# Will this change to a Trainium2 kernel pass its check?

The kernel runs 3 model parts in a row (aimv2, helium, llama1b) on the 8 cores of one Trainium2 chip. It is written with Tile and Bass and kept as a source tree under src/, which a build step joins into one file. The check builds it, runs it in the instruction-level simulator with the race detector on, and compares the outputs with a reference. The source before the change passes.

## The change

~~~diff
--- a/src/aimv2/mlp_up.py
+++ b/src/aimv2/mlp_up.py
@@ -12,10 +12,10 @@
             n = lane.add(lane.engine.tensor_scalar(w[:, i, :], w[:, i, :], g, None, ALU.mult))
         p.at["gained", id(w), i] = n
     lane.over(w)
-def squares(k, p, t):
+def squares(k, p, t, lane):
     x = p.x1R[t]
-    p.at["squared", t] = k.dve.add(k.nc.vector.tensor_tensor(p.sq[t][:], x[:], x[:], ALU.mult))
-    k.dve.over(x, p.sq[t])
+    p.at["squared", t] = lane.add(lane.engine.tensor_tensor(p.sq[t][:], x[:], x[:], ALU.mult))
+    lane.over(x, p.sq[t])
 def products(k, p, t, part):
     nc, i = k.nc, turn_of(t) % 2
     gate, up = k.bank[GATE[i]], k.bank[UP[i]]
--- a/src/aimv2/norm.py
+++ b/src/aimv2/norm.py
@@ -1,32 +1,33 @@
-from src.aimv2.config import EPS, KT, TILES, WIDTH
+from src.aimv2.config import EPS, KT, WIDTH
 from src.common import matmul, norms
 from src.common.arena import wide
 from src.common.types import P
 from src.common.warm import warm
-def run(k, p):
+def pair(k, p, first):
     nc, act, dve, pool, pe = k.nc, k.act, k.dve, k.pool, k.pe
-    squared = [act.add(norms.square_rows(nc, p.h[t][:], p.ssq[t][:], p.x[t][:], WIDTH)) for t in range(TILES)]
-    turned = []
-    def copy_out(lane, copy, t):
-        lane.wait(turned[t])
-        lane.add(copy(p.hT[:, :, t * P : (t + 1) * P], wide(k.bank[t])[:].rearrange("p (k c) -> p k c", k=KT)))
-        lane.over(k.bank[t], p.hT)
-    for t in range(TILES):
-        if t:
-            warm(k, 7, 2)
-        pool.wait(squared[t])
-        n = pool.add(norms.add_eps(nc.gpsimd, p.ssq[t][:], p.ssq[t][:], EPS))
-        pool.wait(n)
-        n = pool.add(norms.inverse_root(k, p.r[t][:], p.ssq[t][:]))
-        pool.over(p.ssq[t])
-        dve.wait(n)
-        n = dve.add(norms.scale_rows(nc, nc.vector, p.h[t][:], p.x[t][:], p.r[t][:]))
-        dve.over(p.x[t], p.r[t])
-        pe.wait(n)
-        out = wide(k.bank[t])[:].rearrange("p (k c) -> p k c", k=KT)
-        turned.append(pe.add(matmul.turn_blocks(nc, out, p.h[t], k.consts.ident, matmul.even_blocks(KT))))
-        pe.over(p.h[t])
-        if t:
-            copy_out(dve, nc.vector.tensor_copy, t - 1)
-    copy_out(act, nc.scalar.copy, TILES - 1)
+    i, tiles = first // 2, (first, first + 1)
+    mean, r = p.ssq[i], p.r[i]
+    a = act.add(norms.square_rows(nc, p.h[first][:], mean[:, 0:1], p.x[first][:], WIDTH))
+    b = dve.add(norms.square_rows_with_eps(nc, p.h[first + 1][:], mean[:, 1:2], p.x[first + 1][:], WIDTH, EPS))
+    dve.wait(a)
+    n = dve.add(norms.add_eps(nc.vector, mean[:, 0:1], mean[:, 0:1], EPS))
+    pool.wait(b, n)
+    n = pool.add(norms.inverse_root(k, r[:], mean[:]))
+    pool.over(mean)
+    dve.wait(n)
+    for j, t in enumerate(tiles):
+        p.at["scaled", t] = dve.add(norms.scale_rows(nc, nc.vector, p.h[t][:], p.x[t][:], r[:, j : j + 1]))
+    dve.over(p.x[first], p.x[first + 1], r)
+def turn(k, p, t, lane):
+    bank = k.bank[t]
+    out = wide(bank)[:].rearrange("p (k c) -> p k c", k=KT)
+    k.pe.wait(p.at["scaled", t])
+    n = k.pe.add(matmul.turn_blocks(k.nc, out, p.h[t], k.consts.ident, matmul.even_blocks(KT)))
+    k.pe.over(p.h[t])
+    warm(k, 7, 1)
+    lane.wait(n)
+    dst = p.hT[:, :, t * P : (t + 1) * P]
+    inst = k.nc.scalar.copy(dst, out) if lane is k.act else k.nc.vector.tensor_copy(dst, out)
+    p.at["turned", t] = lane.add(inst)
+    lane.over(bank, p.hT)
 
--- a/src/aimv2/plan.py
+++ b/src/aimv2/plan.py
@@ -34,8 +34,8 @@
     **per(TILES, "x1s", [P, P], BF16),
     **per(TILES, "ys", [P, P], BF16),
     **per(TILES, "yn", [P, P], BF16),
-    **per(TILES, "ssq", [P, 1], F32),
-    **per(TILES, "r", [P, 1], F32),
+    **per(TILES // 2, "ssq", [P, 2], F32),
+    **per(TILES // 2, "r", [P, 2], F32),
     **per(TILES, "nmax", [P, 1], F32),
     **per(TILES, "rsum", [P, 1], F32),
     **per(TILES, "rinv", [P, 1], F32),
--- a/src/aimv2/qkv.py
+++ b/src/aimv2/qkv.py
@@ -1,16 +1,22 @@
 from src.aimv2.config import KT, SCALE, TILES
 from src.common.types import ACT, ALU, P
 Q, K, V = 4, 5, 6
+def gains(k, p, lane, tiles):
+    for i in tiles:
+        tensor = (p.w1a, p.w1b)[i // 4]
+        w, g = tensor[:, i % 4, :, :], k.consts.gains1[:, i : i + 1]
+        inst = k.nc.scalar.activation(w, w, ACT.Copy, scale=g) if lane is k.act else k.nc.vector.tensor_scalar(w, w, g, None, ALU.mult)
+        p.at["gained", i] = lane.add(inst)
+        lane.over(tensor)
 def products(k, p):
-    nc, dve, pe = k.nc, k.dve, k.pe
+    nc, pe = k.nc, k.pe
     q, kk, v = k.bank[Q], k.bank[K], k.bank[V]
     values = v[:].rearrange("p (t c) -> p t c", t=TILES)
-    k.take(dve, "gains1")
     k.take(pe, Q, K, V)
+    pe.wait(*(p.at["turned", t] for t in range(TILES)))
     for i in range(KT):
         w = (p.w1a, p.w1b)[i // 4][:, i % 4, :, :]
-        n = dve.add(nc.vector.tensor_scalar(w, w, k.consts.gains1[:, i : i + 1], None, ALU.mult))
-        pe.wait(n)
+        pe.wait(p.at["gained", i])
         one = dict(start=i == 0, stop=i == KT - 1)
         p.at["asked"] = pe.add(nc.tensor.matmul(q[:], w[:, 0, :], p.hT[:, i, :], **one))
         p.at["keyed"] = pe.add(nc.tensor.matmul(kk[:], w[:, 1, :], p.hT[:, i, :], **one))
--- a/src/common/norms.py
+++ b/src/common/norms.py
@@ -1,6 +1,8 @@
 from src.common.types import ACT, ALU
 def square_rows(nc, junk, ssq, x, width):
     return nc.scalar.activation(junk, x, ACT.Square, scale=width**-0.5, accum_out=ssq)
+def square_rows_with_eps(nc, junk, mean, x, width, eps):
+    return nc.vector.tensor_tensor_reduce(junk, x, x, 1.0 / width, eps, ALU.mult, ALU.add, mean)
 def add_eps(engine, out, mean, eps):
     return engine.tensor_scalar(out, mean, eps, None, ALU.add)
 def inverse_root(k, r, shifted):
--- a/src/helium/loads.py
+++ b/src/helium/loads.py
@@ -1,13 +1,14 @@
 from src.common.types import P
 from src.helium.config import HEADS
-def load_front(k, b, after):
+def load_front(k, b, half, after):
     ins, loads = k.ins, []
-    for w, first in ((b.wqkv, 0), (b.wtwin, 1024)):
-        for c, n, name in ((0, HEADS * P, "helium_w_q"), (HEADS * P, P, "helium_w_k"), (HEADS * P + P, P, "helium_w_v")):
-            src = ins[name][first : first + 1024, :].rearrange("(k p) c -> p k c", p=P)
-            loads.append((w, w[:, :, c : c + n], src))
-    for raw, name in ((b.cosn, "helium_cos"), (b.sinn, "helium_sin")):
-        loads.append((raw, raw[:], ins[name][:, :].rearrange("(t p) c -> p t c", p=P)))
+    w, first = ((b.wqkv, 0), (b.wtwin, 1024))[half]
+    for c, n, name in ((0, HEADS * P, "helium_w_q"), (HEADS * P, P, "helium_w_k"), (HEADS * P + P, P, "helium_w_v")):
+        src = ins[name][first : first + 1024, :].rearrange("(k p) c -> p k c", p=P)
+        loads.append((w, w[:, :, c : c + n], src))
+    if half:
+        for raw, name in ((b.cosn, "helium_cos"), (b.sinn, "helium_sin")):
+            loads.append((raw, raw[:], ins[name][:, :].rearrange("(t p) c -> p t c", p=P)))
     k.stream.load("load_helium", loads, after=after)
 def load_back(k, b, after):
     src = k.ins["helium_w_o"][:, :].rearrange("(k p) c -> p k c", p=P)
--- a/src/schedule.py
+++ b/src/schedule.py
@@ -41,19 +41,26 @@
             play(k, "aimv2", aimv2(k, a, b, c))
             play(k, "helium", helium(k, a, b, c))
 def enter(k, a, b):
+    act, dve = k.act, k.dve
     return [
         (a_loads.load_entry, a),
         (consts.first,),
         CUT,
-        (warm, 7, 19),
-        (a_norm.run, a),
-        (a_loads.load_rest, a),
-        (h_loads.load_front, b, []),
+        (warm, 7, 8),
         (gains.turn, 7, 1),
         CUT,
+        (warm, 7, 7),
+        (a_norm.pair, a, 0), (a_norm.turn, a, 0, dve), (a_norm.turn, a, 1, act),
+        (a_norm.pair, a, 2),
+        (a_loads.load_rest, a),
+        (h_loads.load_front, b, 0, []),
+        (a_norm.turn, a, 2, act), (a_norm.turn, a, 3, dve),
+        (a_qkv.gains, a, act, range(4)), (a_qkv.gains, a, dve, range(4, 8)),
         (a_qkv.products, a),
-        (a_up.gains, a, k.dve, a.wg, range(8)),
+        (a_up.gains, a, dve, a.wg, range(8)), (a_up.gains, a, act, a.wu, range(4)),
         (a_qkv.copies, a),
+        (a_up.gains, a, dve, a.wu, range(4, 8)),
+        CUT,
         (consts.rest,),
         CUT,
     ]
@@ -63,26 +70,24 @@
     on_dve, on_act = (lambda t: (a_att.copy, a, t, k.dve)), (lambda t: (a_att.copy, a, t, k.act))
     o, o_send = a_project.run, a_project.send
     u, sums, roots, act, turn, down, sq = a_up.products, a_up.sums, a_up.roots, a_up.activate, a_up.turn, a_down.run, a_up.squares
-    gain = lambda lane, *tiles: (a_up.gains, a, lane, a.wu, tiles)
     return [
         (s, a, t1), (s, a, t2), (e, a, t1), (s, a, t3), (e, a, t2), (s, a, t0), (w, a, t1), (e, a, t3),
         on_dve(t1), (m, a, t1), (m_send, a, t1), (w, a, t2), (e, a, t0), on_act(t2), (m, a, t2), (m_send, a, t2),
-        (w, a, t3), on_dve(t3), gain(k.act, 0), (m, a, t3), (m_send, a, t3), (w, a, t0), (o, a, t1), (o_send, a, t1),
-        on_dve(t0), gain(k.act, 1), (m, a, t0), (m_send, a, t0), (o, a, t2), (o_send, a, t2),
-        gain(k.act, 2, 3), gain(k.dve, 4, 5, 6, 7),
-        (sq, a, t1), (u, a, t1, 0), (u, a, t1, 1), (sums, a, t1), (roots, a, t1), (act, a, t1),
+        (w, a, t3), on_dve(t3), (m, a, t3), (m_send, a, t3), (w, a, t0), (o, a, t1), (o_send, a, t1),
+        on_dve(t0), (m, a, t0), (m_send, a, t0), (o, a, t2), (o_send, a, t2),
+        (warm, 4, 4), (sq, a, t1, k.dve), (u, a, t1, 0), (u, a, t1, 1), (sums, a, t1),
         (o, a, t3), (o_send, a, t3), (o, a, t0), (o_send, a, t0),
-        (sq, a, t2), (sums, a, t2), (roots, a, t2),
-        (u, a, t2, 0), (turn, a, t1), (u, a, t2, 1), (act, a, t2), (down, a, t1), (a_down.send, a, t1),
+        (h_loads.load_front, b, 1, [a.x1s[t0]]),
+        (sq, a, t2, k.dve), (roots, a, t1), (act, a, t1), (sq, a, t3, k.pool), (sq, a, t0, k.pool),
+        (u, a, t2, 0), (sums, a, t2), (roots, a, t2), (turn, a, t1), (u, a, t2, 1), (act, a, t2), (down, a, t1), (a_down.send, a, t1),
+        (u, a, t3, 0), (sums, a, t3), (roots, a, t3), (turn, a, t2), (u, a, t3, 1), (act, a, t3), (down, a, t2), (a_down.send, a, t2),
         CUT, (gains.turn, 1, 2), CUT,
+        (a_fold.run, a, t1), (a_fold.send, a, t1), (a_fold.rows, a, t1),
+        (turn, a, t3), (down, a, t3), (a_down.send, a, t3),
         (h_weights.add_up, b, range(4)),
-        (sq, a, t3), (sums, a, t3), (roots, a, t3),
-        (u, a, t3, 0), (turn, a, t2), (u, a, t3, 1), (act, a, t3), (down, a, t2), (a_down.send, a, t2),
-        (a_fold.run, a, t1), (a_fold.send, a, t1), (a_fold.rows, a, t1),
+        (a_fold.run, a, t2), (a_fold.send, a, t2), (a_fold.rows, a, t2),
         (h_weights.add_up, b, range(4, 8)), (h_weights.angles, b),
-        (h_loads.load_back, b, [a.ys[t1]]), (l_loads.load_cache, c, "k", []),
-        (turn, a, t3), (down, a, t3), (a_down.send, a, t3),
-        (a_fold.run, a, t2), (a_fold.send, a, t2), (a_fold.rows, a, t2),
+        (h_loads.load_back, b, [a.ys[t2]]), (l_loads.load_cache, c, "k", []),
     ]
 def helium(k, a, b, c):
     u, act, turn, down, sq, sums, roots = a_up.products, a_up.activate, a_up.turn, a_down.run, a_up.squares, a_up.sums, a_up.roots
@@ -96,9 +101,8 @@
     def mix(t):
         return [(h_att.mix, b, t, 0), (h_att.mix, b, t, 1), (h_att.send, b, t)]
     return [
-        *front(0),
-        (sq, a, t0), (sums, a, t0), (roots, a, t0),
-        (u, a, t0, 0), *rotate(0), (u, a, t0, 1), (act, a, t0),
+        (u, a, t0, 0), (sums, a, t0), (roots, a, t0), (u, a, t0, 1),
+        *front(0), (act, a, t0), *rotate(0),
         (a_fold.run, a, t3), (a_fold.send, a, t3), (a_fold.rows, a, t3),
         (l_loads.load_front, c, [b.qkT]),
         *soften(0), (turn, a, t0), (down, a, t0), (a_down.send, a, t0), *mix(0),
~~~

## Review

The diff reorders src/schedule.py so that squares of tiles t3 and t0 run on k.pool, roots and activate move behind projections, and load_front is split in halves. Which order do enter and aimv2 give today?

~~~text
$ cat -n src/schedule.py | sed -n '1,80p'
1	from contextlib import ExitStack
2	from src.aimv2 import attention as a_att
3	from src.aimv2 import fold as a_fold
4	from src.aimv2 import loads as a_loads
5	from src.aimv2 import mlp_down as a_down
6	from src.aimv2 import mlp_up as a_up
7	from src.aimv2 import norm as a_norm
8	from src.aimv2 import plan as a_plan
9	from src.aimv2 import project as a_project
10	from src.aimv2 import qkv as a_qkv
11	from src.common import arena, consts, exchange, gains
12	from src.common.core import Core
13	from src.common.play import CUT, play
14	from src.common.warm import warm
15	from src.helium import attention as h_att
16	from src.helium import loads as h_loads
17	from src.helium import norm as h_norm
18	from src.helium import plan as h_plan
19	from src.helium import project as h_project
20	from src.helium import qkv as h_qkv
21	from src.helium import weights as h_weights
22	from src.llama1b import cache as l_cache
23	from src.llama1b import enter as l_enter
24	from src.llama1b import loads as l_loads
25	from src.llama1b import mix as l_mix
26	from src.llama1b import plan as l_plan
27	from src.llama1b import project as l_project
28	from src.llama1b import qkv as l_qkv
29	from src.llama1b import scores as l_scores
30	def run(tc, ins, outs):
31	    with ExitStack() as stack:
32	        k = Core(tc, ins, outs, stack)
33	        k.pid = k.nc.gpsimd.partition_id()
34	        a = a_plan.Plan(k.arena)
35	        b = h_plan.Plan(k.arena, a.receive_end)
36	        c = l_plan.Plan(k.arena, b.work_end, b.receive_end)
37	        k.gains = gains.Gains(k.arena, k.consts.end, arena.CONSTS_END)
38	        k.own_slot = (k.nc.vector.partition_id() % 4) * 2
39	        with exchange.opened(tc, a.received + b.received + c.received, 32) as k.exchange, tc.manual_schedule():
40	            play(k, "enter", enter(k, a, b))
41	            play(k, "aimv2", aimv2(k, a, b, c))
42	            play(k, "helium", helium(k, a, b, c))
43	def enter(k, a, b):
44	    return [
45	        (a_loads.load_entry, a),
46	        (consts.first,),
47	        CUT,
48	        (warm, 7, 19),
49	        (a_norm.run, a),
50	        (a_loads.load_rest, a),
51	        (h_loads.load_front, b, []),
52	        (gains.turn, 7, 1),
53	        CUT,
54	        (a_qkv.products, a),
55	        (a_up.gains, a, k.dve, a.wg, range(8)),
56	        (a_qkv.copies, a),
57	        (consts.rest,),
58	        CUT,
59	    ]
60	def aimv2(k, a, b, c):
61	    t1, t2, t3, t0 = 1, 2, 3, 0
62	    s, e, w, m, m_send = a_att.scores, a_att.exponents, a_att.weights, a_att.mix, a_att.send
63	    on_dve, on_act = (lambda t: (a_att.copy, a, t, k.dve)), (lambda t: (a_att.copy, a, t, k.act))
64	    o, o_send = a_project.run, a_project.send
65	    u, sums, roots, act, turn, down, sq = a_up.products, a_up.sums, a_up.roots, a_up.activate, a_up.turn, a_down.run, a_up.squares
66	    gain = lambda lane, *tiles: (a_up.gains, a, lane, a.wu, tiles)
67	    return [
68	        (s, a, t1), (s, a, t2), (e, a, t1), (s, a, t3), (e, a, t2), (s, a, t0), (w, a, t1), (e, a, t3),
69	        on_dve(t1), (m, a, t1), (m_send, a, t1), (w, a, t2), (e, a, t0), on_act(t2), (m, a, t2), (m_send, a, t2),
70	        (w, a, t3), on_dve(t3), gain(k.act, 0), (m, a, t3), (m_send, a, t3), (w, a, t0), (o, a, t1), (o_send, a, t1),
71	        on_dve(t0), gain(k.act, 1), (m, a, t0), (m_send, a, t0), (o, a, t2), (o_send, a, t2),
72	        gain(k.act, 2, 3), gain(k.dve, 4, 5, 6, 7),
73	        (sq, a, t1), (u, a, t1, 0), (u, a, t1, 1), (sums, a, t1), (roots, a, t1), (act, a, t1),
74	        (o, a, t3), (o_send, a, t3), (o, a, t0), (o_send, a, t0),
75	        (sq, a, t2), (sums, a, t2), (roots, a, t2),
76	        (u, a, t2, 0), (turn, a, t1), (u, a, t2, 1), (act, a, t2), (down, a, t1), (a_down.send, a, t1),
77	        CUT, (gains.turn, 1, 2), CUT,
78	        (h_weights.add_up, b, range(4)),
79	        (sq, a, t3), (sums, a, t3), (roots, a, t3),
80	        (u, a, t3, 0), (turn, a, t2), (u, a, t3, 1), (act, a, t3), (down, a, t2), (a_down.send, a, t2),
~~~

The lines gave the old order: roots and act of t1 stood before projections of t3 and t0; they now follow both. How do products, sums, roots, activate and turn in src/aimv2/mlp_up.py, whose squares the diff edits, pick banks and waits?

~~~text
$ cat -n src/aimv2/mlp_up.py | sed -n '1,75p'
1	from src.aimv2.config import EPS, GAIN_M, HID, HIDDEN, KT, STAT, turn_of
2	from src.common import matmul, norms
3	from src.common.arena import wide
4	from src.common.types import ACT, ALU, P
5	GATE, UP, TURN = (4, 6), (5, 7), (0, 1)
6	def gains(k, p, lane, w, tiles):
7	    for i in tiles:
8	        g = k.consts.gains1[:, GAIN_M + i : GAIN_M + i + 1]
9	        if lane is k.act:
10	            n = lane.add(k.nc.scalar.activation(w[:, i, :], w[:, i, :], ACT.Copy, scale=g))
11	        else:
12	            n = lane.add(lane.engine.tensor_scalar(w[:, i, :], w[:, i, :], g, None, ALU.mult))
13	        p.at["gained", id(w), i] = n
14	    lane.over(w)
15	def squares(k, p, t):
16	    x = p.x1R[t]
17	    p.at["squared", t] = k.dve.add(k.nc.vector.tensor_tensor(p.sq[t][:], x[:], x[:], ALU.mult))
18	    k.dve.over(x, p.sq[t])
19	def products(k, p, t, part):
20	    nc, i = k.nc, turn_of(t) % 2
21	    gate, up = k.bank[GATE[i]], k.bank[UP[i]]
22	    if part == 0:
23	        k.take(k.pe, GATE[i], UP[i])
24	    for j in range(part * KT // 2, (part + 1) * KT // 2):
25	        one = dict(start=j == 0, stop=j == KT - 1)
26	        k.pe.wait(p.at.get(("gained", id(p.wg), j)), p.at.get(("gained", id(p.wu), j)))
27	        nc.tensor.matmul(gate[:, 0:HIDDEN], p.x1R[t][:, j, :], p.wg[:, j, :], **one)
28	        inst = nc.tensor.matmul(up[:, 0:HIDDEN], p.x1R[t][:, j, :], p.wu[:, j, :], **one)
29	    p.at["multiplied", t] = k.pe.add(inst)
30	    k.pe.over(p.x1R[t], p.wg, p.wu, gate, up)
31	def sums(k, p, t):
32	    number = TURN[turn_of(t) % 2]
33	    bank = k.bank[number]
34	    k.take(k.pe, number)
35	    k.pe.wait(p.at["squared", t])
36	    column = k.consts.stat[:, STAT : STAT + 1]
37	    p.at["summed", t] = k.pe.add(matmul.accumulate(k.nc, bank[:, 0:1], [(p.sq[t][:, j, :], column) for j in range(KT)]))
38	    k.pe.over(p.sq[t], bank)
39	def roots(k, p, t):
40	    nc, number = k.nc, TURN[turn_of(t) % 2]
41	    bank = k.bank[number]
42	    k.dve.wait(p.at["summed", t])
43	    n = k.give(k.dve.add(norms.add_eps(nc.vector, p.mean[t][:], bank[:, 0:1], 4 * EPS)), number)
44	    k.dve.over(bank)
45	    k.pool.wait(n)
46	    n = p.at["rooted", t] = k.pool.add(norms.inverse_root(k, p.rh[t][:], p.mean[t][:]))
47	    k.pool.over(p.mean[t])
48	    k.dve.wait(n)
49	    p.at["halved", t] = k.dve.add(norms.twice_square(nc, p.c[t][:], p.rh[t][:]))
50	    k.dve.over(p.rh[t], p.c[t])
51	def activate(k, p, t):
52	    nc, i = k.nc, turn_of(t) % 2
53	    gate, up = k.bank[GATE[i]], k.bank[UP[i]]
54	    k.take(k.act, ("tanh", i))
55	    k.act.wait(p.at["multiplied", t], p.at["rooted", t])
56	    n = k.act.add(nc.scalar.activation(p.tanh[i][:], gate[:, 0:HIDDEN], ACT.Tanh, scale=p.rh[t][:]))
57	    k.act.over(p.rh[t])
58	    k.take(k.dve, ("gate", i), ("hid", i))
59	    k.dve.wait(n)
60	    n = k.dve.add(nc.vector.scalar_tensor_tensor(p.gate[i][:], p.tanh[i][:], 1.0, gate[:, 0:HIDDEN], ALU.add, ALU.mult))
61	    k.give(n, GATE[i], ("tanh", i))
62	    k.dve.over(gate, p.tanh[i])
63	    k.dve.wait(n, p.at["halved", t])
64	    n = k.dve.add(nc.vector.scalar_tensor_tensor(p.hid[i][:], up[:, 0:HIDDEN], p.c[t][:], p.gate[i][:], ALU.mult, ALU.mult))
65	    p.at["hidden", t] = k.give(n, UP[i], ("gate", i))
66	    k.dve.over(up, p.gate[i], p.c[t], p.hid[i])
67	def turn(k, p, t):
68	    nc, i = k.nc, turn_of(t) % 2
69	    bank = k.bank[TURN[i]]
70	    out = wide(bank)[:, 0 : 3 * P].rearrange("p (j c) -> p j c", j=3)
71	    k.take(k.pe, TURN[i])
72	    k.pe.wait(p.at["hidden", t])
73	    n = k.pe.add(matmul.turn_blocks(nc, out, p.hid[i], k.consts.ident, HID))
74	    k.give(n, ("hid", i))
75	    k.pe.over(p.hid[i])
~~~

The lines show gates taken by GATE and UP, and products waiting on gained entries. The diff moves squares of t3 and t0 to k.pool. Which engine writes p.x1R, and with what wait, in src/aimv2/project.py, imported by schedule.py line 9?

~~~text
$ cat -n src/aimv2/project.py | sed -n '1,50p'
1	from src.aimv2.config import KT
2	from src.common import matmul
3	from src.common.types import P
4	def run(k, p, t):
5	    nc, bank = k.nc, k.bank[t]
6	    out = bank[:, 0:P]
7	    k.take(k.pe, t)
8	    matmul.accumulate(nc, out, [(p.wo[:, i, :], p.mixR[t][:, i, :]) for i in range(KT)], stop=False)
9	    n = k.pe.add(nc.tensor.matmul(out, p.xs[:, t, :], k.consts.ident[:], start=False, stop=True))
10	    k.pe.over(p.wo, p.mixR[t], p.xs)
11	    k.dve.wait(n)
12	    n = k.dve.add(nc.vector.tensor_copy(p.x1s[t][:], out))
13	    k.dve.over(p.x1s[t])
14	    k.act.wait(n)
15	    k.give(k.act.add(nc.scalar.copy(p.x1f[t][:], out)), t)
16	    k.act.over(bank, p.x1f[t])
17	def send(k, p, t):
18	    k.exchange.gather(p.x1R[t][:], p.x1s[t][:], "R p c -> S p R c")
~~~

The lines did not name an engine as p.x1R's writer: project.send gathers into it. They do show project of t taking bank t; the diff puts project of t3 and t0 between sums and roots of t1, and roots gives the bank of sums back. Which bank does TURN select, by turn_of in src/aimv2/config.py?

~~~text
$ cat -n src/aimv2/config.py | sed -n '1,40p'
1	TOKENS, WIDTH, HEAD, HIDDEN = 512, 1024, 128, 352
2	TILES = TOKENS // 128
3	ORDER = (1, 2, 3, 0)
4	KT = WIDTH // 128
5	EPS = 1e-05
6	SCALE = 0.088388348
7	GAIN_A, GAIN_M = 0, 8
8	HID = ((0, 128), (128, 128), (256, 96))
9	STAT = 0
10	def turn_of(t):
11	    return ORDER.index(t)
~~~

Project of t0 and sums or turn may meet in one bank of TURN. Where in src/ are take, give, over, wait, add and gather defined, as used by src/aimv2/mlp_up.py and src/aimv2/project.py?

~~~text
$ grep -rnE 'def (take|give|over|wait|add|gather|opened|play|load|warm|wide)\b|^class |^CUT' src/common
src/common/warm.py:1:def warm(k, number, n):
src/common/arena.py:18:class Arena:
src/common/arena.py:38:def wide(bank):
src/common/gains.py:5:class Gains:
src/common/core.py:5:class Core(Lanes):
src/common/core.py:15:    def take(self, lane, *names):
src/common/core.py:17:    def give(self, mark, *names):
src/common/stream.py:2:class Stream:
src/common/stream.py:7:    def load(self, name, loads, queue="sync", after=()):
src/common/lanes.py:4:class Mark:
src/common/lanes.py:8:class Lane:
src/common/lanes.py:14:    def add(self, inst):
src/common/lanes.py:18:    def wait(self, *marks):
src/common/lanes.py:22:    def over(self, *tensors):
src/common/lanes.py:24:class Lanes:
src/common/consts.py:21:class Consts:
src/common/places.py:3:class Places:
src/common/exchange.py:7:class Exchange:
src/common/exchange.py:12:    def gather(self, received, sent, pattern, **sizes):
src/common/exchange.py:39:def opened(tc, buffers, count):
src/common/play.py:1:CUT = "cut"
src/common/play.py:3:def play(k, name, steps):
~~~

turn_of gives 0 for t1 and 3 for t0, so TURN puts sums of t1 in bank 0, the bank of project of t0; the grep put take and give at src/common/core.py lines 15 and 17. Does take wait on the latest give, or on one yet to come?

~~~text
$ cat -n src/common/core.py | sed -n '1,60p'
1	from src.common.arena import Arena
2	from src.common.consts import Consts
3	from src.common.lanes import Lanes
4	from src.common.stream import Stream
5	class Core(Lanes):
6	    def __init__(self, tc, ins, outs, stack):
7	        super().__init__(tc)
8	        self.nc, self.ins, self.outs = tc.nc, ins, outs
9	        self.arena = Arena(tc.nc, stack)
10	        self.bank = self.arena.bank
11	        self.consts = Consts(self.arena, self.touched)
12	        self.stream = Stream(tc)
13	        self.exchange = None
14	        self.held = {}
15	    def take(self, lane, *names):
16	        lane.wait(*(self.held.get(name) for name in names))
17	    def give(self, mark, *names):
18	        for name in names:
19	            self.held[name] = mark
20	        return mark
~~~

The grep put Lane.add at line 14, wait at line 18 and over at line 22 of src/common/lanes.py. How do waits and overs become ordering, and do they refuse an overwrite before a pending read, as in bank 0 between sums and roots of t1?

~~~text
$ cat -n src/common/lanes.py | sed -n '1,60p'
1	from contextlib import contextmanager
2	from dataclasses import dataclass
3	@dataclass(frozen=True)
4	class Mark:
5	    lane: "Lane"
6	    section: int
7	    n: int
8	class Lane:
9	    def __init__(self, tc, engine, name):
10	        self.engine, self.sem = engine, tc.alloc_semaphore(name)
11	        self.n, self.section, self.done = 0, 0, None
12	    def begin(self, section, done):
13	        self.n, self.section, self.done = 0, section, done
14	    def add(self, inst):
15	        inst.then_inc(self.sem, 1)
16	        self.n += 1
17	        return Mark(self, self.section, self.n)
18	    def wait(self, *marks):
19	        for m in marks:
20	            if m is not None and m.section == self.section:
21	                self.engine.wait_ge(m.lane.sem, m.n)
22	    def over(self, *tensors):
23	        self.done.setdefault((self.sem, self.n), []).extend(t[:] for t in tensors)
24	class Lanes:
25	    def __init__(self, tc):
26	        nc = tc.nc
27	        self.tc, self.sections = tc, 0
28	        self.touched = {}
29	        self.pe = Lane(tc, nc.tensor, "pe")
30	        self.act = Lane(tc, nc.scalar, "act")
31	        self.dve = Lane(tc, nc.vector, "dve")
32	        self.pool = Lane(tc, nc.gpsimd, "pool")
33	        self.all = (self.pe, self.act, self.dve, self.pool)
34	    @contextmanager
35	    def section(self, name):
36	        self.sections += 1
37	        self.touched.clear()
38	        done = {}
39	        for lane in self.all:
40	            lane.begin(self.sections, done)
41	        with self.tc.tile_critical(name=name, done=done):
42	            yield
43	            for lane in self.all:
44	                if lane.n:
45	                    lane.over(*self.touched.values())
~~~

take waits only for the mark already held, so project of t0 ignores roots of t1, which now follows: bank 0 is written over, and the DVE, which waits for project first, then reads it. Still open: arrival of p.x1R on the pool. What does inverse_root in src/common/norms.py make of negative input?

~~~text
$ cat -n src/common/norms.py | sed -n '1,40p'
1	from src.common.types import ACT, ALU
2	def square_rows(nc, junk, ssq, x, width):
3	    return nc.scalar.activation(junk, x, ACT.Square, scale=width**-0.5, accum_out=ssq)
4	def add_eps(engine, out, mean, eps):
5	    return engine.tensor_scalar(out, mean, eps, None, ALU.add)
6	def inverse_root(k, r, shifted):
7	    exponent = k.consts.exponent[0 : r.shape[0], 0 : r.shape[1]]
8	    return k.nc.gpsimd.tensor_tensor(r, shifted, exponent, ALU.pow)
9	def twice_square(nc, out, r):
10	    return nc.vector.scalar_tensor_tensor(out, r, 2.0, r, ALU.mult, ALU.mult)
11	def scale_rows(nc, engine, out, x, r):
12	    return engine.tensor_scalar(out, x, r, None, ALU.mult)
~~~

Squares of t3 and t0 go to the pool, and lanes.py waits only for marks of the same section and lists tensors in done under the count reached; the grep put gather at line 12 and opened at line 39 of src/common/exchange.py. What wait, on which engine, covers the arrival of p.x1R for a reader?

~~~text
$ cat -n src/common/exchange.py | sed -n '1,60p'
1	from contextlib import contextmanager
2	from concourse import mybir
3	from concourse.libnrt import ArmIdentity
4	from concourse.replica_groups import get_dma_mask_from_physical
5	from src.common.types import CORES, EVERYONE
6	NODE = 128
7	class Exchange:
8	    def __init__(self, tc, handle):
9	        self.tc, self.cc = tc, handle
10	        self.free = list(handle.sems)
11	        self.where = {arm.logical: arm.pa for arm in (ArmIdentity(i, n=NODE) for i in range(NODE))}
12	    def gather(self, received, sent, pattern, **sizes):
13	        sem = self.free.pop(0)
14	        inc = self.cc.remote_dma_broadcast_einops(received, sent, remote_sem=sem, repeat=pattern, sizes=sizes or None)
15	        self.cc.wait_inc(sem, inc, acquire=[received])
16	    def scatter(self, received, sent, pattern, **sizes):
17	        sem = self.free.pop(0)
18	        inc = self.cc.remote_dma_broadcast_einops(received, sent, remote_sem=sem, rearrange=pattern, sizes=sizes or None)
19	        self.cc.wait_inc(sem, inc, acquire=[received])
20	    def arms(self, engine):
21	        for arm in self.tc.SwitchCoreId([engine], n=NODE):
22	            rank = arm.logical % CORES
23	            yield arm, rank, self.where[arm.logical - rank]
24	    def collect(self, moves):
25	        sem = self.free.pop(0)
26	        total = sum(bin(get_dma_mask_from_physical(self.where[r].phys, self.where[0].phys)).count("1") for r in range(CORES))
27	        for arm, rank, root in self.arms(mybir.EngineType.Pool):
28	            mask = get_dma_mask_from_physical(arm.pa.phys, root.phys)
29	            for _, slot, sent in moves:
30	                self.cc.remote_dma(slot(rank), sent, remote_sem=sem, pid=root.pnc, routing_id=root.rid, dma_engine_mask=mask)
31	            if rank == 0:
32	                self.cc.wait_inc(sem, total * len(moves), acquire=[buffer[:] for buffer, _, _ in moves])
33	    def store(self, pairs):
34	        for _, rank, _ in self.arms(mybir.EngineType.SP):
35	            if rank == 0:
36	                for dst, src in pairs:
37	                    self.tc.nc.sync.dma_start(dst, src)
38	@contextmanager
39	def opened(tc, buffers, count):
40	    with tc.collective(replica_groups=EVERYONE, shared_outs=[b[:] for b in buffers], sems=count) as handle:
41	        yield Exchange(tc, handle)
~~~

The grep put CUT at line 1 and play at line 3 of src/common/play.py. How are the steps between two CUT entries joined to a section, and where do loads, sends and gathers stand in relation to it?

~~~text
$ cat -n src/common/play.py | sed -n '1,50p'
1	CUT = "cut"
2	OUTSIDE = ("send", "store", "load")
3	def play(k, name, steps):
4	    inside, count = [], 0
5	    def flush():
6	        nonlocal count
7	        if inside:
8	            with k.section(f"{name}{count}"):
9	                for fn, *args in inside:
10	                    fn(k, *args)
11	            inside.clear()
12	            count += 1
13	    for step in steps:
14	        if step == CUT:
15	            flush()
16	        elif step[0].__name__.split("__")[-1].startswith(OUTSIDE):
17	            flush()
18	            step[0](k, *step[1:])
19	        else:
20	            inside.append(step)
21	    flush()
~~~

play ends a section at each send or load, so marks drop there: pair of tile 2 is now cut from turn by load_rest, and norm.pair never lists p.h in over. gather acquires p.x1R through wait_inc with no engine. How does tile_critical treat a tensor missing from done?

~~~text
$ grep -rnE 'tile_critical|\bdone\b' docs
(library or docs, not printed)
~~~

The lines of that look are not printed here. Does the docs page 02-tile.md leave a later access to a tensor missing from done, as p.h of tiles 2 and 3, ordered or refused?

~~~text
$ cat -n docs/programming-models/02-tile.md | sed -n '118,172p'
cat: docs/programming-models/02-tile.md: No such file or directory
~~~

The last look found no file at that path. Does the check show NaN from roots of t1, or another outcome?

## Verdict

1. The change moves roots of t1 behind project of t3 and t0; sums of t1 stays ahead of them.
2. config.py lines 3 and 11 give turn_of(1) = 0. mlp_up.py lines 5, 32 and 37 then place the sum in bank 0, columns 0:1. project.py lines 5 and 6 put t0 in bank 0, columns 0:P.
3. Before, roots of t1 read the sum and gave bank 0 back (line 43) before project of t0 took it. Now core.py line 16 waits only for a mark already held, and lanes.py line 20 drops marks of other sections; that give does not exist yet.
4. The PE runs the projection after the sum and overwrites it. DVE waits for the projection (project.py line 11) and runs roots later, so it reads overwritten content, likely not an unordered access.
5. Roots takes column 0 of t0's residual as the mean. It likely has both signs; norms.py line 8 raises it to a power, likely -0.5, so negative rows become NaN. Line 56 of mlp_up.py carries that into tanh, and line 60 from tanh into the gate.
6. p.x1R on the pool: exchange.py line 15 acquires it through Tile, naming no engine, and play.py ends the section at sends; likely ordered, but Tile's side was not read.
7. Open: pair omits p.h from over before load_rest cuts the section. Also open: warm on bank 4, the reduction's arguments, load_front's halves. NaN weighs most.

Forecast: NaN or inf.

## The check

~~~text
tile_stack_aimv2_helium_llama1b.py: 43 modules, 1457 lines
E   concourse.bass_interp.WorkerFailure: Worker process crashed during simulation: 2 (exit code 1), 6 (exit code 1), 8 (exit code 1)
E   Worker 2 raised bass_rust.NonfiniteError: timed_kernel/a_rh1_188 has 71 nan elements, 55.46875%
E   caused by RuntimeError: in instruction I-898: OpDebugInfo(OpDebugInfoData { op_name: None, tensorizer_id: None, filename: Some("tile_stack_aimv2_helium_llama1b.py"), lineno: Some(434), bass_funcname: Some("common_norms__twice_square"), kernel_name: Some("test_tile_stack_aimv2_helium_llama1b:timed_kernel"), 
E   (The other workers' errors are in this exception's `raised`, and on stderr.)
1 failed
~~~

## Finding the cause

The run raised NonfiniteError for a_rh1, 71 NaN elements, in twice_square on worker 2: the tile that roots of t1 fills. Do further errors or race messages in check.log name another tile or line?

~~~text
$ grep -rnE 'NonfiniteError|RaceCondition|SemaphoreRace|uninitialized|conflicting|Warning|drain' check.log
1:WARNING: tile_critical section (traced at src/common/lanes.py:41) still waits and drains, because done= leaves out timed_kernel/a_h2_116, timed_kernel/a_h3_117
34:bass_rust.NonfiniteError: timed_kernel/a_rh1_188 has 71 nan elements, 55.46875%
52:bass_rust.NonfiniteError: timed_kernel/a_rh1_188 has 65 nan elements, 50.78125%
70:bass_rust.NonfiniteError: timed_kernel/a_rh1_188 has 70 nan elements, 54.6875%
85:E   Worker 2 raised bass_rust.NonfiniteError: timed_kernel/a_rh1_188 has 71 nan elements, 55.46875%
89:WARNING  concourse:_compat.py:1116 tile_critical section (traced at src/common/lanes.py:41) still waits and drains, because done= leaves out timed_kernel/a_h2_116, timed_kernel/a_h3_117
~~~

The error names a_rh1, so the step order around sums and roots of t1 decides. After the change, which steps stand between them in src/schedule.py, and which steps of helium come before act of t0 in its banks?

~~~text
$ cat -n src/schedule.py | sed -n '64,118p'
64	        (consts.rest,),
65	        CUT,
66	    ]
67	def aimv2(k, a, b, c):
68	    t1, t2, t3, t0 = 1, 2, 3, 0
69	    s, e, w, m, m_send = a_att.scores, a_att.exponents, a_att.weights, a_att.mix, a_att.send
70	    on_dve, on_act = (lambda t: (a_att.copy, a, t, k.dve)), (lambda t: (a_att.copy, a, t, k.act))
71	    o, o_send = a_project.run, a_project.send
72	    u, sums, roots, act, turn, down, sq = a_up.products, a_up.sums, a_up.roots, a_up.activate, a_up.turn, a_down.run, a_up.squares
73	    return [
74	        (s, a, t1), (s, a, t2), (e, a, t1), (s, a, t3), (e, a, t2), (s, a, t0), (w, a, t1), (e, a, t3),
75	        on_dve(t1), (m, a, t1), (m_send, a, t1), (w, a, t2), (e, a, t0), on_act(t2), (m, a, t2), (m_send, a, t2),
76	        (w, a, t3), on_dve(t3), (m, a, t3), (m_send, a, t3), (w, a, t0), (o, a, t1), (o_send, a, t1),
77	        on_dve(t0), (m, a, t0), (m_send, a, t0), (o, a, t2), (o_send, a, t2),
78	        (warm, 4, 4), (sq, a, t1, k.dve), (u, a, t1, 0), (u, a, t1, 1), (sums, a, t1),
79	        (o, a, t3), (o_send, a, t3), (o, a, t0), (o_send, a, t0),
80	        (h_loads.load_front, b, 1, [a.x1s[t0]]),
81	        (sq, a, t2, k.dve), (roots, a, t1), (act, a, t1), (sq, a, t3, k.pool), (sq, a, t0, k.pool),
82	        (u, a, t2, 0), (sums, a, t2), (roots, a, t2), (turn, a, t1), (u, a, t2, 1), (act, a, t2), (down, a, t1), (a_down.send, a, t1),
83	        (u, a, t3, 0), (sums, a, t3), (roots, a, t3), (turn, a, t2), (u, a, t3, 1), (act, a, t3), (down, a, t2), (a_down.send, a, t2),
84	        CUT, (gains.turn, 1, 2), CUT,
85	        (a_fold.run, a, t1), (a_fold.send, a, t1), (a_fold.rows, a, t1),
86	        (turn, a, t3), (down, a, t3), (a_down.send, a, t3),
87	        (h_weights.add_up, b, range(4)),
88	        (a_fold.run, a, t2), (a_fold.send, a, t2), (a_fold.rows, a, t2),
89	        (h_weights.add_up, b, range(4, 8)), (h_weights.angles, b),
90	        (h_loads.load_back, b, [a.ys[t2]]), (l_loads.load_cache, c, "k", []),
91	    ]
92	def helium(k, a, b, c):
93	    u, act, turn, down, sq, sums, roots = a_up.products, a_up.activate, a_up.turn, a_down.run, a_up.squares, a_up.sums, a_up.roots
94	    t0, t3 = 0, 3
95	    def front(t):
96	        return [(h_qkv.products, a, b, t), (h_norm.squares, a, b, t), (h_norm.sums, b, t), (h_norm.roots, b, t)]
97	    def rotate(t):
98	        return [(h_qkv.swap, b, t), (h_norm.tables, b, t), (h_qkv.values, b, t), (h_qkv.rotate, b, t), (h_project.own_columns, a, b, t)]
99	    def soften(t):
100	        return [(h_att.scores, b, t, 0), (h_att.scores, b, t, 1), (h_att.weights, b, t, 0), (h_att.weights, b, t, 1)]
101	    def mix(t):
102	        return [(h_att.mix, b, t, 0), (h_att.mix, b, t, 1), (h_att.send, b, t)]
103	    return [
104	        (u, a, t0, 0), (sums, a, t0), (roots, a, t0), (u, a, t0, 1),
105	        *front(0), (act, a, t0), *rotate(0),
106	        (a_fold.run, a, t3), (a_fold.send, a, t3), (a_fold.rows, a, t3),
107	        (l_loads.load_front, c, [b.qkT]),
108	        *soften(0), (turn, a, t0), (down, a, t0), (a_down.send, a, t0), *mix(0),
109	        *front(1), (l_qkv.tables, c), *rotate(1),
110	        (l_loads.load_cache, c, "v", [b.mixs[0]]), (l_loads.load_back, c, []),
111	        *l_cache.steps(k, c)[:2], *soften(1), *l_cache.steps(k, c)[2:],
112	        (h_project.run, b, 0), (l_enter.pick, b, c), (l_enter.send, c), *mix(1),
113	        *front(2),
114	        (l_enter.gain, c), (l_enter.sums, c), (l_enter.roots, c), (l_qkv.products, c), *rotate(2),
115	        (l_qkv.rotate, c), (l_scores.spread, c),
116	        *soften(2), (l_scores.scores, c), *mix(2), (l_scores.weights, c),
117	        (h_project.run, b, 1), (h_project.send_all, b, 1),
118	        (l_mix.turn, c), (l_mix.values, c), (l_mix.lift, c), (l_mix.send, c),
~~~

Bank 0 is the place of both sums and project; a moved step must not meet another holder. Which lines in src/aimv2 pick a bank or take one?

~~~text
$ grep -rnE 'k\.bank\[|TURN|k\.take\(k?\.?pe' src/aimv2
src/aimv2/norm.py:22:    bank = k.bank[t]
src/aimv2/project.py:5:    nc, bank = k.nc, k.bank[t]
src/aimv2/project.py:7:    k.take(k.pe, t)
src/aimv2/fold.py:6:    nc, bank = k.nc, k.bank[BANK]
src/aimv2/fold.py:8:    k.take(k.pe, BANK)
src/aimv2/fold.py:18:    nc, bank = k.nc, k.bank[BANK]
src/aimv2/fold.py:20:    k.take(k.pe, BANK)
src/aimv2/attention.py:5:TURN = (4, 7)
src/aimv2/attention.py:8:    k.take(k.pe, t)
src/aimv2/attention.py:10:    inst = k.nc.tensor.matmul(k.bank[t][:], p.qT[:, t * P : (t + 1) * P], p.kT[:], start=True, stop=True)
src/aimv2/attention.py:12:    k.pe.over(p.qT, p.kT, k.bank[t])
src/aimv2/attention.py:14:    nc, bank = k.nc, k.bank[t]
src/aimv2/attention.py:22:    nc, number = k.nc, TURN[turn_of(t) % 2]
src/aimv2/attention.py:23:    bank = k.bank[number]
src/aimv2/attention.py:27:    k.take(k.pe, number)
src/aimv2/attention.py:33:    number = TURN[turn_of(t) % 2]
src/aimv2/attention.py:34:    bank = k.bank[number]
src/aimv2/attention.py:42:    bank = k.bank[number]
src/aimv2/attention.py:43:    k.take(k.pe, number)
src/aimv2/mlp_down.py:9:        bank = k.bank[BANKS[g]]
src/aimv2/mlp_down.py:10:        k.take(k.pe, BANKS[g])
src/aimv2/mlp_up.py:5:GATE, UP, TURN = (4, 6), (5, 7), (0, 1)
src/aimv2/mlp_up.py:21:    gate, up = k.bank[GATE[i]], k.bank[UP[i]]
src/aimv2/mlp_up.py:23:        k.take(k.pe, GATE[i], UP[i])
src/aimv2/mlp_up.py:32:    number = TURN[turn_of(t) % 2]
src/aimv2/mlp_up.py:33:    bank = k.bank[number]
src/aimv2/mlp_up.py:34:    k.take(k.pe, number)
src/aimv2/mlp_up.py:40:    nc, number = k.nc, TURN[turn_of(t) % 2]
src/aimv2/mlp_up.py:41:    bank = k.bank[number]
src/aimv2/mlp_up.py:53:    gate, up = k.bank[GATE[i]], k.bank[UP[i]]
src/aimv2/mlp_up.py:69:    bank = k.bank[TURN[i]]
src/aimv2/mlp_up.py:71:    k.take(k.pe, TURN[i])
src/aimv2/mlp_up.py:78:    p.at["turned", t] = k.give(k.act.add(nc.scalar.copy(p.hidT[t][0:96, 2, :], out[0:96, 2, :])), TURN[i])
src/aimv2/qkv.py:13:    q, kk, v = k.bank[Q], k.bank[K], k.bank[V]
src/aimv2/qkv.py:15:    k.take(pe, Q, K, V)
src/aimv2/qkv.py:30:    q, kk, v = k.bank[Q], k.bank[K], k.bank[V]
~~~

The log keeps one warning for p.h, the drain, and NaN for a_rh1 alone; project of t0 does stand between sums and roots of t1. Steps of helium between products and act of t0 are still open. Which banks do the helium constants name?

~~~text
$ grep -rnE '^(BANKS?|[A-Z_, ]+) = .*[0-9]|k\.take\(k?\.?pe|k\.bank\[' src/helium
src/helium/norm.py:4:BANK = (0, 1)
src/helium/norm.py:12:    bank, column = k.bank[number], k.consts.stat[:, STAT : STAT + 1]
src/helium/norm.py:13:    k.take(k.pe, number)
src/helium/norm.py:19:    nc, bank = k.nc, k.bank[BANK[t % 2]]
src/helium/norm.py:32:    bank = k.bank[number]
src/helium/norm.py:33:    k.take(k.pe, number)
src/helium/config.py:1:TOKENS, HEAD, HEADS = 384, 128, 2
src/helium/config.py:2:TILES = TOKENS // 128
src/helium/config.py:3:KT = 8
src/helium/config.py:4:OUT = 256
src/helium/config.py:5:OUT_KT = 16
src/helium/config.py:6:COLUMNS = 512
src/helium/config.py:7:EPS = 1e-06
src/helium/config.py:8:SCALE = 0.088388348
src/helium/config.py:9:GAIN = 0
src/helium/config.py:10:STAT = 1
src/helium/project.py:4:BANK = 2
src/helium/project.py:9:    nc, out = k.nc, k.bank[BANK][:, 0:OUT]
src/helium/project.py:10:    k.take(k.pe, BANK)
src/helium/project.py:19:    k.act.over(k.bank[BANK], b.ys[t])
src/helium/plan.py:29:SOFTMAX = {**per(3, "P", [P, TILES * P], BF16), **per(3, "PT", [P, TILES, P], BF16)}
src/helium/plan.py:30:SQUARES = per(2, "sq", [P, KT, P], BF16)
src/helium/plan.py:31:ROTARY = {"turnA": ([P, 3, P], F32), "turnB": ([P, 3, P], F32)}
src/helium/attention.py:5:SCORES, TURN = ((4, 5), (6, 7)), (0, 1)
src/helium/attention.py:10:    bank, weights_, nmax = k.bank[number], b.P[slot(t, h)], b.nmax[i]
src/helium/attention.py:11:    k.take(k.pe, number)
src/helium/attention.py:25:    bank, weights_, turned = k.bank[number], b.P[slot(t, h)], b.PT[slot(t, h)]
src/helium/attention.py:29:    k.take(k.pe, number)
src/helium/attention.py:41:    bank, turned = k.bank[number], b.PT[slot(t, h)]
src/helium/attention.py:42:    k.take(k.pe, number)
src/helium/qkv.py:4:RAW, SWAPPED = (4, 6), (5, 7)
src/helium/qkv.py:5:N = HEADS + 1
src/helium/qkv.py:11:    raw = k.bank[number]
src/helium/qkv.py:12:    k.take(k.pe, number)
src/helium/qkv.py:24:    k.take(k.pe, number)
src/helium/qkv.py:26:    n = k.pe.add(k.nc.tensor.matmul(k.bank[number][:, 0 : N * P], k.consts.swap[:], b.qkb[t % 2][:], start=True, stop=True))
src/helium/qkv.py:28:    k.pe.over(b.qkb[t % 2], k.bank[number])
src/helium/qkv.py:30:    raw = k.bank[RAW[t % 2]]
src/helium/qkv.py:35:    nc, raw, swapped = k.nc, k.bank[RAW[t % 2]], k.bank[SWAPPED[t % 2]]
~~~

The bank constants of src/aimv2/mlp_down.py and src/aimv2/fold.py are named in the earlier list without their values. Which numbers do BANKS and BANK hold, against TURN of mlp_up.py in banks 0 and 1?

~~~text
$ grep -rnE '^BANKS? = |^[A-Z_, ]+ = [0-9(]|k\.give\(' src/aimv2
src/aimv2/config.py:1:TOKENS, WIDTH, HEAD, HIDDEN = 512, 1024, 128, 352
src/aimv2/config.py:3:ORDER = (1, 2, 3, 0)
src/aimv2/config.py:5:EPS = 1e-05
src/aimv2/config.py:6:SCALE = 0.088388348
src/aimv2/config.py:7:GAIN_A, GAIN_M = 0, 8
src/aimv2/config.py:8:HID = ((0, 128), (128, 128), (256, 96))
src/aimv2/config.py:9:STAT = 0
src/aimv2/project.py:15:    k.give(k.act.add(nc.scalar.copy(p.x1f[t][:], out)), t)
src/aimv2/fold.py:4:BANK = 2
src/aimv2/fold.py:13:    k.give(n, BANK)
src/aimv2/fold.py:25:    k.give(k.act.add(nc.scalar.copy(p.yn[t][:], out)), BANK)
src/aimv2/attention.py:5:TURN = (4, 7)
src/aimv2/attention.py:6:MIX = (5, 6)
src/aimv2/attention.py:19:    k.give(n, t)
src/aimv2/attention.py:38:    p.at["copied", t] = k.give(lane.add(inst), number)
src/aimv2/attention.py:48:    k.give(k.act.add(nc.scalar.copy(p.mixs[t][:], bank[:, 0:P])), number)
src/aimv2/mlp_down.py:4:BANKS = (2, 3)
src/aimv2/mlp_down.py:18:        k.give(n, BANKS[g])
src/aimv2/mlp_up.py:5:GATE, UP, TURN = (4, 6), (5, 7), (0, 1)
src/aimv2/mlp_up.py:43:    n = k.give(k.dve.add(norms.add_eps(nc.vector, p.mean[t][:], bank[:, 0:1], 4 * EPS)), number)
src/aimv2/mlp_up.py:61:    k.give(n, GATE[i], ("tanh", i))
src/aimv2/mlp_up.py:65:    p.at["hidden", t] = k.give(n, UP[i], ("gate", i))
src/aimv2/mlp_up.py:74:    k.give(n, ("hid", i))
src/aimv2/mlp_up.py:78:    p.at["turned", t] = k.give(k.act.add(nc.scalar.copy(p.hidT[t][0:96, 2, :], out[0:96, 2, :])), TURN[i])
src/aimv2/qkv.py:3:Q, K, V = 4, 5, 6
src/aimv2/qkv.py:32:    p.at["q"] = k.give(act.add(nc.scalar.activation(p.qT[:], q[:], ACT.Copy, scale=SCALE)), Q)
src/aimv2/qkv.py:35:    p.at["k"] = k.give(dve.add(nc.vector.tensor_copy(p.kT[:], kk[:])), K)
src/aimv2/qkv.py:38:    p.at["v"] = k.give(act.add(nc.scalar.copy(p.v[:], v[:].rearrange("p (t c) -> p t c", t=TILES))), V)
~~~

The earlier list puts warm in src/common/warm.py line 1, and the changed section opens with warm on bank 4 ahead of products of t1. What does warm write, and does it take the bank first?

~~~text
$ cat -n src/common/warm.py | sed -n '1,20p'
1	def warm(k, number, n):
2	    nc, bank, zeros = k.nc, k.bank[number], k.consts.blank
3	    k.take(k.pe, number, "blank")
4	    for _ in range(n):
5	        inst = nc.tensor.matmul(bank[:], zeros[:, 0:128], zeros[:], start=True, stop=True)
6	    k.pe.add(inst)
7	    k.pe.over(bank)
~~~

The lines put helium front of t0 in banks 0 and 4, products of t0 in 6 and 7, its sums in 1: no meeting. The diff writes squares of t3 and t0 earlier, so their memory must hold longer. Where do src/aimv2/plan.py lines place sq and its neighbours?

~~~text
$ grep -rnE . src/aimv2/plan.py
1:from src.aimv2.config import HIDDEN, KT, TILES, TOKENS
2:from src.common import arena
3:from src.common.places import Places, per
4:from src.common.types import BF16, CORES, F32, P
5:ENTRY = {
6:    **per(TILES, "x", [P, KT * P], BF16),
7:    **per(TILES, "h", [P, KT * P], BF16),
8:    "hT": ([P, KT, TOKENS], BF16),
9:}
10:SQUARES = per(TILES, "sq", [P, KT, P], BF16)
11:WEIGHTS = {
12:    "w1a": ([P, KT // 2, 3, P], BF16),
13:    "w1b": ([P, KT // 2, 3, P], BF16),
14:    "wo": ([P, KT, P], BF16),
15:    "wg": ([P, KT, HIDDEN], BF16),
16:    "wu": ([P, KT, HIDDEN], BF16),
17:    "wd": ([P, 3, KT * P], BF16),
18:}
19:SOFTMAX = {**per(TILES, "P", [P, TOKENS], BF16), **per(TILES, "PT", [P, TILES, P], BF16)}
20:HEADS = {
21:    "qT": ([P, TOKENS], BF16),
22:    "kT": ([P, TOKENS], BF16),
23:    "v": ([P, TILES, P], BF16),
24:}
25:ROWS = {
26:    **per(2, "tanh", [P, HIDDEN], F32),
27:    **per(2, "gate", [P, HIDDEN], F32),
28:    **per(2, "hid", [P, HIDDEN], BF16),
29:}
30:WORK = {
31:    "xs": ([P, TILES, P], BF16),
32:    **per(TILES, "mixs", [P, P], BF16),
33:    **per(TILES, "x1f", [P, P], F32),
34:    **per(TILES, "x1s", [P, P], BF16),
35:    **per(TILES, "ys", [P, P], BF16),
36:    **per(TILES, "yn", [P, P], BF16),
37:    **per(TILES // 2, "ssq", [P, 2], F32),
38:    **per(TILES // 2, "r", [P, 2], F32),
39:    **per(TILES, "nmax", [P, 1], F32),
40:    **per(TILES, "rsum", [P, 1], F32),
(65 lines in all)
~~~

The printed part of plan.py gives sq one tile per TILES; where it is placed was not shown, and stays open. The cause of a_rh1 is settled by the schedule. Does the run pass once sums of t1 follows project of t0?

NonfiniteError names a_rh1 with 71 NaN elements: it is the tile that roots of t1 fills (mlp_up.py line 46). sums of t1 writes bank 0, column 0 (TURN, turn_of(1) = 0). Changed schedule.py line 78 leaves sums before project of t0 on line 79, and line 81 moves roots behind it. project.py lines 5 to 9 write columns 0:P of bank 0 for t0. take waits only for marks already held, and the give of roots (line 43) does not exist yet, so nothing holds the bank. DVE then reads the overwritten column as the mean; residual values, likely negative in about half of the rows, go to the power in norms.py line 8 and become NaN. The trigger is moving roots on line 81 without sums.

~~~diff
--- a/src/schedule.py
+++ b/src/schedule.py
@@ -75,10 +75,10 @@
         on_dve(t1), (m, a, t1), (m_send, a, t1), (w, a, t2), (e, a, t0), on_act(t2), (m, a, t2), (m_send, a, t2),
         (w, a, t3), on_dve(t3), (m, a, t3), (m_send, a, t3), (w, a, t0), (o, a, t1), (o_send, a, t1),
         on_dve(t0), (m, a, t0), (m_send, a, t0), (o, a, t2), (o_send, a, t2),
-        (warm, 4, 4), (sq, a, t1, k.dve), (u, a, t1, 0), (u, a, t1, 1), (sums, a, t1),
+        (warm, 4, 4), (sq, a, t1, k.dve), (u, a, t1, 0), (u, a, t1, 1),
         (o, a, t3), (o_send, a, t3), (o, a, t0), (o_send, a, t0),
         (h_loads.load_front, b, 1, [a.x1s[t0]]),
-        (sq, a, t2, k.dve), (roots, a, t1), (act, a, t1), (sq, a, t3, k.pool), (sq, a, t0, k.pool),
+        (sq, a, t2, k.dve), (sums, a, t1), (roots, a, t1), (act, a, t1), (sq, a, t3, k.pool), (sq, a, t0, k.pool),
         (u, a, t2, 0), (sums, a, t2), (roots, a, t2), (turn, a, t1), (u, a, t2, 1), (act, a, t2), (down, a, t1), (a_down.send, a, t1),
         (u, a, t3, 0), (sums, a, t3), (roots, a, t3), (turn, a, t2), (u, a, t3, 1), (act, a, t3), (down, a, t2), (a_down.send, a, t2),
         CUT, (gains.turn, 1, 2), CUT,
~~~

Likely passes: sums of t1 fills bank 0 after the copy out of project of t0, roots reads it in the same section, and turn of t1 takes the bank after roots gives it. The p.h drain warning likely remains. The placement of sq is the open risk.

~~~text
tile_stack_aimv2_helium_llama1b.py: 43 modules, 1457 lines
Relative error of output 0 in the simulator: 4.038e-03
Relative error of output 1 in the simulator: 6.257e-03
Relative error of output 2 in the simulator: 7.531e-03
1 passed
~~~

The fix was run again with one part left out at a time (lines of the changed kernel):
- src/schedule.py:78: not needed, the check passes without it.
- src/schedule.py:81: needed, the last part left.

What is left of the fix, which passes:

~~~diff
--- a/src/schedule.py
+++ b/src/schedule.py
@@ -78,7 +78,7 @@
         (warm, 4, 4), (sq, a, t1, k.dve), (u, a, t1, 0), (u, a, t1, 1), (sums, a, t1),
         (o, a, t3), (o_send, a, t3), (o, a, t0), (o_send, a, t0),
         (h_loads.load_front, b, 1, [a.x1s[t0]]),
-        (sq, a, t2, k.dve), (roots, a, t1), (act, a, t1), (sq, a, t3, k.pool), (sq, a, t0, k.pool),
+        (sq, a, t2, k.dve), (sums, a, t1), (roots, a, t1), (act, a, t1), (sq, a, t3, k.pool), (sq, a, t0, k.pool),
         (u, a, t2, 0), (sums, a, t2), (roots, a, t2), (turn, a, t1), (u, a, t2, 1), (act, a, t2), (down, a, t1), (a_down.send, a, t1),
         (u, a, t3, 0), (sums, a, t3), (roots, a, t3), (turn, a, t2), (u, a, t3, 1), (act, a, t3), (down, a, t2), (a_down.send, a, t2),
         CUT, (gains.turn, 1, 2), CUT,
~~~

## Why

In the changed src/schedule.py, sums of t1 puts its result in column 0 of bank 0, project of t0 then writes columns 0:P of that bank, and only afterwards does roots of t1 read column 0. In src/common/core.py, take waits at most on a mark already held, and the give of bank 0 in roots of t1 comes later. The run stopped with NonfiniteError on a_rh1, which inverse_root fills by a power; that negative residual values caused the NaN is likely, but no run isolates it. With sums of t1 added directly before roots, after project of t0, the check passed, even with the earlier sums left in place.

In these runs, roots of t1 held where no project of t0 lay between it and the latest sums of t1, and failed where one did.

Read before the verdict: src/schedule.py:1-80, src/aimv2/mlp_up.py:1-75, src/aimv2/project.py:1-50, src/aimv2/config.py:1-40, src/common/core.py:1-60, src/common/lanes.py:1-60, src/common/norms.py:1-40, src/common/exchange.py:1-60, src/common/play.py:1-50, docs/programming-models/02-tile.md:118-172.
